# Will this change to a Trainium2 kernel pass its check?

The kernel runs 3 model parts in a row (siglip, confl, internlm) on the 8 cores of one Trainium2 chip. It is written with Tile and Bass and kept as a source tree under src/, which a build step joins into one file. The check builds it, runs it in the instruction-level simulator with the race detector on, and compares the outputs with a reference. The source before the change passes.

## The change

~~~diff
--- a/src/common/warm.py
+++ b/src/common/warm.py
@@ -2,6 +2,9 @@
     zeros = a["sel"][:, 0, 16:17].broadcast_to([128, 512])
     for _ in range(n):
         nc.tensor.matmul(a.f32(bank), a["ident"][:, :], zeros, start=True, stop=True, skip_group_check=True)
+def shift(nc, a, n, bank):
+    for _ in range(n):
+        nc.tensor.matmul(a.f32(bank, 1), a["ident"][:, :], a["sel"][:, 0, 16:17], start=True, stop=True, skip_group_check=True)
 def table(nc, a, func, i):
     nc.scalar.activation(a["junk"][0:1, i : i + 1], a["ident32"][0:1, 0:1], func)
 
--- a/src/internlm/mix.py
+++ b/src/internlm/mix.py
@@ -47,7 +47,7 @@
     t.wait_ge(*stream.at(plan.WO))
     t.wait_ge(s.free, ARRIVE)
     t.matmul(ps, a["ident"][:, :], columns(a)[:, 0, :], start=True, stop=False, skip_group_check=True)
-    warm(nc, a, 10, 1)
+    warm(nc, a, 15, 1)
     t.wait_ge(s.gat[0], ARRIVE * arrived)
     for k in range(16):
         r, g = divmod(k, 2)
--- a/src/schedule.py
+++ b/src/schedule.py
@@ -51,7 +51,6 @@
     sff.down(nc, a, s, stream, 1, {1: lambda: out(0, 1)})
     table(nc, a, ACT.Silu, 1)
     tables.turn(nc, a, s)
-    warm(nc, a, 3, 4)
     up1 = lambda h, hooks: ff.up(nc, a, s, stream, h, "f1", 10 + 4 * h, 3, C("b_f1up"), cplan.F1UP, hooks)
     down1 = lambda h, hooks: ff.down(nc, a, s, stream, h, "f1", 10 + 4 * h, (24 + 4 * h, 20 + 4 * h, 4), cplan.F1DOWN, hooks)
     up1(0, {2: lambda: take(1), 3: lambda: go(1, 1)})
@@ -74,7 +73,6 @@
     cqkv.project(nc, a, s, stream, 0, 4, C1)
     out(1, 2)
     cqkv.rotate(nc, a, s, 0)
-    warm(nc, a, 4, 5)
     cqkv.project(nc, a, s, stream, 1, 4, C1)
     table(nc, a, ACT.Exp, 2)
     cqkv.rotate(nc, a, s, 1)
--- a/src/siglip/attn.py
+++ b/src/siglip/attn.py
@@ -1,4 +1,5 @@
 from src.common import attention, gains, mlp
+from src.common.warm import shift
 from src.siglip import chain, ff, plan, qkv
 from src.siglip.config import D, DH
 def run(nc, a, s, stream):
@@ -6,6 +7,7 @@
     k = lambda hd: a["kT"][:, hd, :]
     v = lambda c, hd: a["V"][:, c, hd * DH : hd * DH + DH]
     mix = lambda hd, h: a["mixT"][0:DH, hd, h * 256 : h * 256 + 256]
+    shift(nc, a, 78, 2)
     for sem in (s.qk_dve, s.qk_act):
         nc.tensor.wait_ge(sem, 2)
     def fill():
~~~

## Review

The diff adds shift, 78 matmuls into bank 2 at the head of run in src/siglip/attn.py, before the waits on s.qk_dve and s.qk_act. Which reads and writes of PSUM banks surround that place, and what waits does run hold after it?

~~~text
$ cat -n src/siglip/attn.py | sed -n '1,60p'
1	from src.common import attention, gains, mlp
2	from src.siglip import chain, ff, plan, qkv
3	from src.siglip.config import D, DH
4	def run(nc, a, s, stream):
5	    q = lambda hd, t: a["qT"][:, hd, t * 128 : t * 128 + 128]
6	    k = lambda hd: a["kT"][:, hd, :]
7	    v = lambda c, hd: a["V"][:, c, hd * DH : hd * DH + DH]
8	    mix = lambda hd, h: a["mixT"][0:DH, hd, h * 256 : h * 256 + 256]
9	    for sem in (s.qk_dve, s.qk_act):
10	        nc.tensor.wait_ge(sem, 2)
11	    def fill():
12	        qkv.keys(nc, a, s, 1, (0, 1))
13	        qkv.keep_q(nc, a, s, 1)
14	    def values():
15	        nc.tensor.wait_ge(s.qk_dve, 4)
16	        for u in range(2):
17	            qkv.values(nc, a, s, u)
18	    def rest():
19	        for u in range(2, 4):
20	            qkv.values(nc, a, s, u)
21	        nc.tensor.wait_ge(s.v_act, 2)
22	        nc.tensor.wait_ge(s.v_dve, 2)
23	    half0 = project(nc, a, s, stream, 0)
24	    attention.run(nc, a, s, 0, q, k, v, mix, lambda hd: a["qkvb"][0:DH, 4 + hd : 5 + hd], DH, 0, fill, {0: [values], 1: [rest], 8: half0[0:3], 9: half0[3:6]})
25	    mlp.down(project(nc, a, s, stream, 1), {})
26	    chain.loaded(nc, s, stream)
27	    gains.keep(nc, a, s)
28	    nc.vector.wait_ge(*stream.at(plan.UP))
29	    gains.scale(nc, a, s, gains.M, lambda c: a["sg_up"][:, c, :], lambda c: a["sw_up"][:, c, :])
30	    chain.collect(nc, a, s, 0, lambda: ff.fold(nc, a, s, stream, (0, 1), False))
31	    ff.fold(nc, a, s, stream, (2, 3, 4), True)
32	def project(nc, a, s, stream, h):
33	    lhs = lambda m, u: a["mixT"][:, m, h * 256 + u * 128 : h * 256 + u * 128 + 128]
34	    ready = [(s.at_x, 2 * h + 1), (s.at_x, 2 * h + 2)]
35	    return mlp.steps(nc, a, s, h, (6 * h, 4 * h, 2 * h), D, lhs, [128, 128], a["sw_o"], ready, stream.at(plan.WO), (1, 4), banks=(2, 3, 0, 1))
~~~

Those lines show that run waits s.qk_dve and s.qk_act at 2 and later calls qkv.keys, keep_q and values, but they name no bank for them. Where over src/ are s.qk_dve, s.qk_act, warm, shift and the f32 accessor used or defined?

~~~text
$ grep -rnE 'qk_dve|qk_act|warm\(|import.*warm|def f32|qkv\.(keys|queries|project|keep)|"ident"\]|"sel"\]' src
src/schedule.py:8:from src.common.warm import table, warm
src/schedule.py:37:    warm(nc, a, 3, 2)
src/schedule.py:43:    warm(nc, a, 7, 2)
src/schedule.py:54:    warm(nc, a, 3, 4)
src/schedule.py:63:    warm(nc, a, 7, 0)
src/schedule.py:73:    warm(nc, a, 10, 0)
src/schedule.py:74:    cqkv.project(nc, a, s, stream, 0, 4, C1)
src/schedule.py:77:    warm(nc, a, 4, 5)
src/schedule.py:78:    cqkv.project(nc, a, s, stream, 1, 4, C1)
src/schedule.py:96:    warm(nc, a, 5, 2)
src/schedule.py:98:    warm(nc, a, 4, 2)
src/schedule.py:121:    warm(nc, a, 7, 2)
src/schedule.py:147:    warm(nc, a, 9, 0)
src/schedule.py:151:    iqkv.project(nc, a, s, 7)
src/internlm/mix.py:3:from src.common.warm import warm
src/internlm/mix.py:49:    t.matmul(ps, a["ident"][:, :], columns(a)[:, 0, :], start=True, stop=False, skip_group_check=True)
src/internlm/mix.py:50:    warm(nc, a, 10, 1)
src/internlm/scores.py:26:    t.transpose(a.b16(6, B), a["vT"][:, :], a["ident"][:, :]).then_inc(s.il_pe, 1)
src/internlm/scores.py:66:        d.tensor_scalar(a["idiag"][:, g, :], a["ident"][:, :], t[:, 8 + g : 9 + g], t[:, 6 + g : 7 + g], ALU.mult, ALU.mult)
src/internlm/scores.py:71:            i = nc.tensor.transpose(pt[:, x * 128 : x * 128 + 128], a["iPz"][:, g, x, :, :].rearrange("b z p -> b (z p)"), a["ident"][:, :])
src/internlm/keys.py:15:            x = t.transpose(ps[:, r * 128 : r * 128 + 128], raw[:, lo : lo + 128], a["ident"][:, :])
src/common/warm.py:1:def warm(nc, a, n, bank):
src/common/warm.py:2:    zeros = a["sel"][:, 0, 16:17].broadcast_to([128, 512])
src/common/warm.py:4:        nc.tensor.matmul(a.f32(bank), a["ident"][:, :], zeros, start=True, stop=True, skip_group_check=True)
src/common/arena.py:24:    def f32(self, i, n=512):
src/common/vectors.py:18:    t, one = nc.tensor, a["ident"][0:1, 0:1]
src/common/vectors.py:20:        t.matmul(ps, a["ident"][:, :], a["sel"][:, 0, 16:17].broadcast_to([128, vec.w]), start=True, stop=True, skip_group_check=True)
src/common/own.py:15:    return (a["selh"], a["selgh"]) if k in DIRECT[h] and k in HALVED else (a["sel"], a["selg"])
src/common/attention.py:33:    eng.tensor_scalar(a["inverse"][:, i % 3, :], a["ident"][:, :], sm[:, 2:3], None, ALU.mult).then_inc(s.at_p, 1)
src/common/sems.py:3:vec_in1 vec_in2 vec_in3 qk_pe qk_dve qk_act v_pe
src/confl/chain.py:17:        i = t.matmul(new[32 * g : 32 * g + 32, lo : lo + n], a["ident"][:, 32 * src : 32 * src + 32], y[:, first : first + n], start=True, stop=True, skip_group_check=True)
src/confl/tables.py:6:    v, cs, ident = nc.vector, a["cs"], a["ident"]
src/confl/tables.py:26:        x = t.transpose(a.b16(7)[:, n * 128 : n * 128 + 128], a["cexp"][:, n, :], a["ident"][:, :])
src/confl/attn.py:2:from src.common.warm import warm
src/confl/attn.py:15:    fill = lambda: (warm(nc, a, 5, attention.PV[0][0]), nc.tensor.wait_ge(s.rot_act, 4))
src/confl/conv.py:66:        nc.tensor.transpose(a.b16(2 + h, 256)[:, (t % 2) * 128 : (t % 2) * 128 + 128], a["cn"][:, t, :], a["ident"][:, :]).then_inc(s.cv_tr, 1)
src/confl/qkv.py:52:        x = t.transpose(a.b16(VT[h], 256)[:, u * 128 : u * 128 + 128], a["vraw"][:, h, u * 128 : u * 128 + 128], a["ident"][:, :])
src/siglip/start.py:22:    qkv.keys(nc, a, s, 0, range(4))
src/siglip/start.py:25:    qkv.keep_q(nc, a, s, 0)
src/siglip/start.py:26:    qkv.keys(nc, a, s, 1, (2, 3))
(49 lines in all)
~~~

The grep showed qkv.keys and keep_q called at src/siglip/start.py lines 22 to 26, and ident and sel as warm's operands. Hazard A: shift overwrites column 0 of bank 2 while keys or queries still lie there unread. Which order do the matmuls and evictions of src/siglip/start.py stand in?

~~~text
$ cat -n src/siglip/start.py | sed -n '1,40p'
1	from src.common import own
2	from src.siglip import entry, qkv
3	from src.siglip.config import W
4	def run(nc, a, s, stream, cols, columns, finish, small):
5	    for h in range(2):
6	        entry.statistics(nc, a, s, h)
7	    for h in range(2):
8	        own.average(nc, a, s, h, -1)
9	    columns()
10	    for h in range(2):
11	        entry.settle(nc, a, s, h)
12	        own.launch(nc, a, s, h, -1, W, h == 0)
13	    qkv.clear(nc, a, s)
14	    qkv.scale_k(nc, a, s, stream)
15	    for part in range(3):
16	        qkv.fold(nc, a, s, stream, part)
17	    qkv.scale(nc, a, s, stream, 0)
18	    finish()
19	    qkv.scale(nc, a, s, stream, 2)
20	    entry.residual(nc, a)
21	    qkv.biases(nc, a, s, cols)
22	    qkv.keys(nc, a, s, 0, range(4))
23	    qkv.order(nc, a, s, 0)
24	    small()
25	    qkv.keep_q(nc, a, s, 0)
26	    qkv.keys(nc, a, s, 1, (2, 3))
27	    qkv.keep_k(nc, a, s)
28	    qkv.order(nc, a, s, 1)
~~~

Hazard A still needs the banks of the siglip keys and queries, and the banks are not in the lines of the last grep. Which lines of src/siglip/qkv.py, called from run in src/siglip/attn.py, name banks, waits and increments?

~~~text
$ grep -rnE . src/siglip/qkv.py
1:from concourse import mybir
2:from src.common import tokens
3:from src.common.exchange import ARRIVE
4:from src.siglip import plan
5:from src.siglip.config import DH, HEADS, K, QKV, SCALE
6:ALU = mybir.AluOpType
7:ACT = mybir.ActivationFunctionType
8:BANKS = (4, 7, 5, 6)
9:V = (2, 4)
10:def clear(nc, a, s):
11:    for n in ("sw_o", "qT", "kT", "mixT"):
12:        x = nc.gpsimd.memset(a[n][64:128, :, :], 0.0)
13:        n in ("sw_o", "mixT") and x.then_inc(s.zero, 1)
14:FOLD = 3
15:def fold(nc, a, s, stream, part):
16:    t, w, ps, bias = nc.tensor, a["sw_qkv"], a.f32(FOLD, 6), a["biasA"]
17:    t.wait_ge(s.col_act, 1)
18:    t.wait_ge(*stream.at(plan.WQ + part))
19:    for hd in range(HEADS):
20:        out = ps[0:DH, 2 * part + hd : 2 * part + hd + 1]
21:        for c in range(K):
22:            x = t.matmul(out, w[:, part, c, hd * DH : hd * DH + DH], bias[:, c : c + 1], start=c == 0, stop=c == K - 1, skip_group_check=True)
23:    part == 2 and x.then_inc(s.fold_pe, 1)
24:def scale(nc, a, s, stream, i):
25:    nc.vector.wait_ge(s.col_act, 1)
26:    nc.vector.wait_ge(*stream.at(plan.WQ + i))
27:    gain = a["gainA"][:, :].unsqueeze(2).broadcast_to([128, K, QKV])
28:    nc.vector.tensor_tensor(a["sg_qkv"][:, i, :, :], a["sw_qkv"][:, i, :, :], gain, ALU.mult).then_inc(s.fold_w, 1)
29:def scale_k(nc, a, s, stream):
30:    nc.scalar.wait_ge(s.col_act, 1)
31:    nc.scalar.wait_ge(*stream.at(plan.WK))
32:    for c in range(K):
33:        x = nc.scalar.activation(a["sg_qkv"][:, 1, c, :], a["sw_qkv"][:, 1, c, :], ACT.Copy, scale=a["gainA"][:, c : c + 1])
34:    x.then_inc(s.fold_k, 1)
35:def biases(nc, a, s, cols):
36:    nc.vector.wait_ge(s.fold_pe, 1)
37:    nc.vector.tensor_tensor(a["qkvb"][0:DH, :], a.f32(FOLD, 6)[0:DH, :], cols[0:DH, 0:6], ALU.add).then_inc(s.fold_dve, 1)
38:def keys(nc, a, s, h, parts):
39:    t, hall, w = nc.tensor, a[f"hall{h}"], a["sg_qkv"]
40:    t.wait_ge(s.gat[h], ARRIVE)
(84 lines in all)
~~~

src/siglip/start.py showed keys 0 with all parts, small(), keys 1 with parts 2 and 3, and order at line 28; src/siglip/qkv.py showed BANKS 4, 7, 5, 6, values in 2 and 4, fold in bank 3. Which waits and readers do keys, keep and values have, and could anything be live in bank 2?

~~~text
$ cat -n src/siglip/qkv.py | sed -n '38,84p'
38	def keys(nc, a, s, h, parts):
39	    t, hall, w = nc.tensor, a[f"hall{h}"], a["sg_qkv"]
40	    t.wait_ge(s.gat[h], ARRIVE)
41	    for g in parts:
42	        i, hd = g // 2, g % 2
43	        t.wait_ge(*((s.fold_w, 1), (s.fold_k, 1))[i])
44	        if g == 3 and h == 0:
45	            t.wait_ge(s.own_dve[1], 2)
46	        if h and not i:
47	            t.wait_ge(s.qk_dve, hd + 1)
48	        ps = a.f32(BANKS[g])[0:DH, h * 256 : h * 256 + 256]
49	        for c in range(K):
50	            x = t.matmul(ps, w[:, i, c, hd * DH : hd * DH + DH], tokens.half(hall, c), start=c == 0, stop=c == K - 1, skip_group_check=True)
51	        x.then_inc(s.qk_pe, 1)
52	def keep_q(nc, a, s, h):
53	    nc.vector.wait_ge(s.zero, 2)
54	    nc.vector.wait_ge(s.fold_dve, 1)
55	    cols = slice(h * 256, h * 256 + 256)
56	    for hd in range(HEADS):
57	        nc.vector.wait_ge(s.qk_pe, 6 * h + hd + 1)
58	        ps, b = a.f32(BANKS[hd])[0:DH, cols], a["qkvb"][0:DH, hd : hd + 1]
59	        nc.vector.tensor_scalar(a["qT"][0:DH, hd, cols], ps, b, SCALE, ALU.add, ALU.mult).then_inc(s.qk_dve, 1)
60	def keep_k(nc, a, s):
61	    nc.scalar.wait_ge(s.zero, 2)
62	    nc.scalar.wait_ge(s.fold_dve, 1)
63	    for hd in range(HEADS):
64	        nc.scalar.wait_ge(s.qk_pe, 5 + hd)
65	        ps, b = a.f32(BANKS[2 + hd])[0:DH, :], a["qkvb"][0:DH, 2 + hd : 3 + hd]
66	        nc.scalar.activation(a["kT"][0:DH, hd, :], ps, ACT.Identity, bias=b).then_inc(s.qk_act, 1)
67	def order(nc, a, s, h):
68	    eng, sem = ((nc.scalar, s.h1_act), (nc.vector, s.h1_dve))[h]
69	    out = a["h1"][:, :, h * 256 : h * 256 + 256].rearrange("p c (u r i) -> p c u r i", u=2, r=8)
70	    src = a[f"hall{h}"][:, :, :].rearrange("p r (c u i) -> p c u r i", u=2, i=16)
71	    eng.wait_ge(s.gat[h], ARRIVE)
72	    (eng.tensor_copy if h else eng.copy)(out, src).then_inc(sem, 1)
73	def values(nc, a, s, u):
74	    t, h1, w, ps = nc.tensor, a["h1"], a["sg_qkv"], a.f32(V[u % 2], QKV)
75	    t.wait_ge(s.fold_w, 2)
76	    u % 2 or t.wait_ge(s.h1_dve if u else s.h1_act, 1)
77	    if u > 1:
78	        t.wait_ge((s.v_act, s.v_dve)[u % 2], 1)
79	    for c in range(K):
80	        x = t.matmul(ps, h1[:, c, u * 128 : u * 128 + 128], w[:, 2, c, :], start=c == 0, stop=c == K - 1)
81	    x.then_inc(s.v_pe, 1)
82	    eng, sem = ((nc.scalar, s.v_act), (nc.vector, s.v_dve))[u % 2]
83	    eng.wait_ge(s.v_pe, u + 1)
84	    (eng.tensor_copy if u % 2 else eng.copy)(a["V"][:, u, 0:QKV], ps).then_inc(sem, 1)
~~~

src/siglip/qkv.py showed siglip keys in banks 4 to 7 and values writing bank 2 from tensor at line 80, read by scalar at line 84, so bank 2's earlier tenant is still open. What does src/schedule.py run before attn.run, and what else stands around the removed warm at line 54 and line 77?

~~~text
$ cat -n src/schedule.py | sed -n '18,80p'
18	ACT = mybir.ActivationFunctionType
19	BF = mybir.dt.bfloat16
20	def blocks(nc, a, s, stream, vs, vc, full):
21	    S, C = (lambda n: a["vecS"][:, vs.col[n] :]), (lambda n: a["vecC"][:, vc.col[n] :])
22	    C1 = lambda n: C(n)[:, 0:1]
23	    key = lambda c: keys.chunk(nc, a, s, stream, c, (4, 7))
24	    got = lambda h, k, factor, seeded=False: chain.collect(nc, a, s, h, k, factor, seeded)
25	    take = lambda h: chain.handover(nc, a, s, h, 1, 288)
26	    go = lambda h, k: chain.settle(nc, a, s, h, k)
27	    out = lambda h, k: own.launch(nc, a, s, h, k, 256)
28	    keep = lambda h, k: own.save(nc, a, s, h, k, 256)
29	    sattn.run(nc, a, s, stream)
30	    table(nc, a, ACT.Gelu_apprx_tanh, 0)
31	    schain.settle(nc, a, s, 0)
32	    gains.add(nc, s, gains.M, (S("b_up")[:, 0:4], a.f32(7, 4)), (S("b_up")[0:26, 4:5], a.f32(7, 5)[0:26, 4:5]))
33	    own.launch(nc, a, s, 0, 0, 288)
34	    own.save(nc, a, s, 0, 0, 288)
35	    schain.collect(nc, a, s, 1)
36	    fold1 = ff.fold(nc, a, s, stream, "f1", gains.F1, 4, cplan.F1UP, C("b_f1up")[:, 0:4])
37	    warm(nc, a, 3, 2)
38	    schain.settle(nc, a, s, 1)
39	    own.launch(nc, a, s, 1, 0, 288)
40	    exchange.window(nc, s)
41	    own.save(nc, a, s, 1, 0, 288)
42	    fold1()
43	    warm(nc, a, 7, 2)
44	    up_bias = S("b_up")[:, 0:5]
45	    sff.up(nc, a, s, stream, 0, up_bias, {})
46	    tables.loaded(nc, s, stream)
47	    tables.expand(nc, a, s, stream, a["taps"])
48	    cqkv.clear(nc, a, s)
49	    sff.down(nc, a, s, stream, 0, {})
50	    sff.up(nc, a, s, stream, 1, up_bias, {3: lambda: take(0), 4: lambda: go(0, 1)})
51	    sff.down(nc, a, s, stream, 1, {1: lambda: out(0, 1)})
52	    table(nc, a, ACT.Silu, 1)
53	    tables.turn(nc, a, s)
54	    warm(nc, a, 3, 4)
55	    up1 = lambda h, hooks: ff.up(nc, a, s, stream, h, "f1", 10 + 4 * h, 3, C("b_f1up"), cplan.F1UP, hooks)
56	    down1 = lambda h, hooks: ff.down(nc, a, s, stream, h, "f1", 10 + 4 * h, (24 + 4 * h, 20 + 4 * h, 4), cplan.F1DOWN, hooks)
57	    up1(0, {2: lambda: take(1), 3: lambda: go(1, 1)})
58	    down1(0, {0: lambda: out(1, 1)})
59	    nc.tensor.wait_ge(s.tab_dve, 3)
60	    key(0)
61	    cqkv.fold(nc, a, s, stream, C("b_q")[:, 0:3])
62	    nc.tensor.wait_ge(s.up_act, 14)
63	    warm(nc, a, 7, 0)
64	    up1(1, {2: lambda: got(0, 2, 0.5), 3: lambda: go(0, 2)})
65	    down1(1, {})
66	    nc.gpsimd.wait_ge(s.sct[1][1], ARRIVE * 3)
67	    out(0, 2)
68	    own.seed(nc, a, s, 1, 2, 256)
69	    key(1)
70	    got(1, 2, 0.5, True)
71	    go(1, 2)
72	    nc.tensor.wait_ge(s.kt_act, 4)
73	    warm(nc, a, 10, 0)
74	    cqkv.project(nc, a, s, stream, 0, 4, C1)
75	    out(1, 2)
76	    cqkv.rotate(nc, a, s, 0)
77	    warm(nc, a, 4, 5)
78	    cqkv.project(nc, a, s, stream, 1, 4, C1)
79	    table(nc, a, ACT.Exp, 2)
80	    cqkv.rotate(nc, a, s, 1)
~~~

src/schedule.py line 29 shows attn.run first in blocks, so any writer of bank 2 before it lies in code called earlier, which these lines do not show. Hazard B: the removed warms at lines 54 and 77 gave values that some bank reader needs. Where are f32 and b16 banks named?

~~~text
$ grep -rnE '(f32|b16)\([^)]|def small|start\.run|vectors\.[a-z]+\(' src
src/prologue.py:11:    vectors.load(nc.sync, vs, a["rowS"], s.vec_in, slice(splan.FIRST))
src/prologue.py:18:    vectors.load(nc.sync, vs, a["rowS"], s.vec_in1, slice(splan.FIRST, None))
src/prologue.py:19:    vectors.load(nc.sync, vt, a["rowT"], s.vec_in3)
src/prologue.py:20:    vectors.load(nc.sync, vc, a["rowC"], s.vec_in2, slice(-cplan.PIDS))
src/prologue.py:21:    vectors.load(nc.scalar, vc, a["rowC"], s.vec_in2, slice(-cplan.PIDS, None))
src/prologue.py:26:    ps = a.f32(7, vs.w)
src/prologue.py:27:    vectors.columns(nc, a, vs, a["rowS"], ps, (s.vec_in, 16 * splan.FIRST), s.vec_pe, slice(0, 18))
src/prologue.py:31:def small(nc, a, s, stream, ins):
src/prologue.py:76:    ps = a.f32(7, vs.w)
src/prologue.py:78:    vectors.columns(nc, a, vs, a["rowS"], ps, (s.vec_in1, 16 * (len(vs.loads) - splan.FIRST)), s.vec_pe, slice(18, None))
src/prologue.py:79:    vectors.keep(nc, ps, a["vecS"][:, 0 : vs.w], (s.vec_pe, 2), s.vec_dve)
src/prologue.py:81:        ps = a.f32((2, 4)[i], vec.w)
src/prologue.py:82:        vectors.columns(nc, a, vec, a[row], ps, (sem, 16 * len(vec.loads)), s.vec_pe)
src/prologue.py:83:        vectors.keep(nc, ps, a[out][:, 0 : vec.w], (s.vec_pe, 3 + i), s.vec_dve)
src/schedule.py:32:    gains.add(nc, s, gains.M, (S("b_up")[:, 0:4], a.f32(7, 4)), (S("b_up")[0:26, 4:5], a.f32(7, 5)[0:26, 4:5]))
src/schedule.py:170:        start.run(nc, a, s, stream, a["vecS"][:, vs.col["b_q"] :], lambda: prologue.first_columns(nc, a, s, vs), lambda: prologue.columns(nc, a, s, vs, vt, vc),
src/internlm/mix.py:11:    nc.tensor.matmul(a.f32(2, 256), a["perm"][:, :], a["y1_1"][:, :], start=True, stop=True).then_inc(s.y2_pe, 1)
src/internlm/mix.py:13:    nc.scalar.copy(a["y2"][:, :], a.f32(2, 256)).then_inc(s.y2_act, 1)
src/internlm/mix.py:26:        ps, mine = a.f32(bank, 2 * n), slice(half * n, half * n + n)
src/internlm/mix.py:46:    t, ps = nc.tensor, a.f32(OUT, 256)
src/internlm/spread.py:20:    nc.tensor.matmul(a.f32(BANK, 1), a["gsum"][:, :], a["mv"][:, 1, 0:1], start=True, stop=True).then_inc(s.il_pe, 1)
src/internlm/spread.py:24:    v.tensor_scalar(tot[:, 1:2], a.f32(BANK, 1), -1.0 / 256, -EPS, ALU.mult, ALU.add)
src/internlm/scores.py:10:    t, ps = nc.tensor, a.f32(2, 256)
src/internlm/scores.py:26:    t.transpose(a.b16(6, B), a["vT"][:, :], a["ident"][:, :]).then_inc(s.il_pe, 1)
src/internlm/scores.py:28:    nc.scalar.copy(a["vN"][:, :], a.b16(6, B)).then_inc(s.il_act, 1)
src/internlm/scores.py:38:    return a.f32(3, 258).rearrange("p (g s) -> p g s", g=2)
src/internlm/scores.py:69:        pt = a.b16(bank, 256)
src/internlm/qkv.py:34:    nc.scalar.copy(a["vT"][:, :], a.f32(7, B)).then_inc(s.il_act, 1)
src/internlm/qkv.py:48:    turn(nc, a, by_group(a.f32(0, 2 * B)), by_group(a["it1"][:, :]), q).then_inc(s.il_dve, 1)
src/internlm/qkv.py:50:    turn(nc, a, a.f32(1, B), a["it2"][:, 0:B], a["rot"][:, :])
src/internlm/keys.py:9:        ps, n = a.b16(banks[i]), 2 * c + i
src/internlm/keys.py:19:        src = a.b16(banks[i]).rearrange("p (r b q) -> p b q r", r=GROUP, b=plan.KB)
src/common/warm.py:4:        nc.tensor.matmul(a.f32(bank), a["ident"][:, :], zeros, start=True, stop=True, skip_group_check=True)
src/common/arena.py:24:    def f32(self, i, n=512):
src/common/arena.py:26:    def b16(self, i, n=1024):
src/common/mlp.py:10:        ps = a.f32((n + m) % 2, 256)
src/common/mlp.py:35:        ps, on_dve = a.f32(bank, cols), q in dve
src/common/own.py:12:        return a.f32(h, W)
src/common/own.py:13:    return a.f32(BANK + h, W) if k in DIRECT[h] else a["xown"][:, h, 0:W]
src/common/own.py:21:    t, ps, direct = nc.tensor, a.f32(BANK + h, W), k in DIRECT[h]
(81 lines in all)
~~~

The grep shows src/prologue.py line 81 putting vector columns into banks 2 and 4 and line 83 keeping them out, a second tenant of bank 2 for hazard A, and src/internlm/qkv.py line 50 for the changed bank 1; src/internlm/mix.py lines 26 and 46 take banks that the listing does not number. Which vector owns bank 2, and does tensor wait for its keep?

~~~text
$ cat -n src/prologue.py | sed -n '24,86p'
24	    return here
25	def first_columns(nc, a, s, vs):
26	    ps = a.f32(7, vs.w)
27	    vectors.columns(nc, a, vs, a["rowS"], ps, (s.vec_in, 16 * splan.FIRST), s.vec_pe, slice(0, 18))
28	    nc.scalar.wait_ge(s.vec_pe, 1)
29	    nc.scalar.copy(a["biasA"][:, :], ps[:, 0:9])
30	    nc.scalar.copy(a["gainA"][:, :], ps[:, 9:18]).then_inc(s.col_act, 1)
31	def small(nc, a, s, stream, ins):
32	    for eng in (nc.scalar, nc.gpsimd):
33	        eng.wait_ge(s.gat[1], ARRIVE)
34	    gains.load(nc.gpsimd, a, s, ins)
35	    splan.load_rows(nc, a, stream, ins)
36	    cplan.load_rows(nc, a, stream, ins)
37	def bulk(nc, a, s, stream, ins, pid):
38	    wait = lambda sem, n: nc.sync.wait_ge(sem, ARRIVE * n)
39	    keys = lambda *r: iplan.keys(nc.sync, a, stream, ins, range(*r))
40	    values = lambda *r: iplan.values(nc.sync, a, stream, ins, range(*r))
41	    wait(s.gat[1], 1)
42	    splan.load_rest(nc, a, s, stream, ins)
43	    cplan.load_first(nc, a, stream, ins)
44	    cplan.load(nc, a, stream, ins, cplan.WO)
45	    cplan.load(nc, a, stream, ins, cplan.PW2)
46	    nc.sync.wait_ge(s.vec_pe, 4)
47	    nc.sync.wait_ge(s.window, 1)
48	    keys(0, 3)
49	    wait(s.sct[0][1], 2)
50	    cplan.load(nc, a, stream, ins, cplan.WQ)
51	    keys(3, 4)
52	    wait(s.sct[1][1], 2)
53	    keys(4, 5)
54	    keys(7, 8)
55	    wait(s.sct[0][1], 3)
56	    keys(5, 7)
57	    wait(s.gat[1], 4)
58	    cplan.load_gated(nc, a, s, ins, pid)
59	    iplan.weights(nc.sync, a, stream, ins)
60	    values(0, 2)
61	    cplan.load_norm(nc, a, s, ins)
62	    wait(s.gat[1], 5)
63	    cplan.load_last(nc.sync, a, stream, ins, cplan.F2UP)
64	    values(2, 3)
65	    wait(s.conv, 1)
66	    cplan.load_last(nc.sync, a, stream, ins, cplan.F2DOWN)
67	    wait(s.sct[1][1], 5)
68	    iplan.last(nc.sync, a, stream, ins)
69	    wait(s.gat[0], 6)
70	    values(3, 4)
71	    wait(s.sct[1][1], 6)
72	    values(4, 5)
73	    wait(s.gat[1], 7)
74	    values(5, 8)
75	def columns(nc, a, s, vs, vt, vc):
76	    ps = a.f32(7, vs.w)
77	    nc.tensor.wait_ge(s.col_act, 1)
78	    vectors.columns(nc, a, vs, a["rowS"], ps, (s.vec_in1, 16 * (len(vs.loads) - splan.FIRST)), s.vec_pe, slice(18, None))
79	    vectors.keep(nc, ps, a["vecS"][:, 0 : vs.w], (s.vec_pe, 2), s.vec_dve)
80	    for i, (vec, row, sem, out) in enumerate(((vt, "rowT", s.vec_in3, "taps"), (vc, "rowC", s.vec_in2, "vecC"))):
81	        ps = a.f32((2, 4)[i], vec.w)
82	        vectors.columns(nc, a, vec, a[row], ps, (sem, 16 * len(vec.loads)), s.vec_pe)
83	        vectors.keep(nc, ps, a[out][:, 0 : vec.w], (s.vec_pe, 3 + i), s.vec_dve)
84	    for eng in (nc.scalar, nc.vector, nc.tensor):
85	        eng.wait_ge(s.vec_dve, 3)
~~~

src/prologue.py lines 81 to 85 answer that taps go through bank 2 and tensor waits s.vec_dve at 3 after that, so this tenant is closed if each keep increments once. Does vec_dve have other increments, who writes sel or ident, and which banks do entry and own take inside start.run?

~~~text
$ grep -rnE 'vec_dve|BANK ?=|BANK,|then_inc\(sem|^def keep|"sel"|'"'"'sel'"'"'|sel =|ident =|a\.f32\(.*(entry|h\b)' src
src/prologue.py:79:    vectors.keep(nc, ps, a["vecS"][:, 0 : vs.w], (s.vec_pe, 2), s.vec_dve)
src/prologue.py:83:        vectors.keep(nc, ps, a[out][:, 0 : vec.w], (s.vec_pe, 3 + i), s.vec_dve)
src/prologue.py:85:        eng.wait_ge(s.vec_dve, 3)
src/internlm/mix.py:40:        copy(a["mixI"][:, :, mine], ps.rearrange("p (g b) -> p g b", g=2)).then_inc(sem, 1)
src/internlm/spread.py:6:BANK = 6
src/internlm/spread.py:20:    nc.tensor.matmul(a.f32(BANK, 1), a["gsum"][:, :], a["mv"][:, 1, 0:1], start=True, stop=True).then_inc(s.il_pe, 1)
src/internlm/spread.py:24:    v.tensor_scalar(tot[:, 1:2], a.f32(BANK, 1), -1.0 / 256, -EPS, ALU.mult, ALU.add)
src/common/warm.py:2:    zeros = a["sel"][:, 0, 16:17].broadcast_to([128, 512])
src/common/gains.py:10:def keep(nc, a, s):
src/common/consts.py:7:    ident, sel, gsum, selg, perm, fold = (a[n] for n in ("ident", "sel", "gsum", "selg", "perm", "fold"))
src/common/plan.py:15:    yield chain(0, 2176, ("ident", BF, 128, 128), ("sel", BF, 128, 2, 32), ("gsum", F, 128, 128), ("selg", BF, 4, 128),
src/common/vectors.py:16:        eng.dma_start(out=row[:, lo : lo + n], in_=ap.rearrange("(r n) -> r n", r=1)).then_inc(sem, 16)
src/common/vectors.py:20:        t.matmul(ps, a["ident"][:, :], a["sel"][:, 0, 16:17].broadcast_to([128, vec.w]), start=True, stop=True, skip_group_check=True)
src/common/vectors.py:24:    x.then_inc(sem, 1)
src/common/vectors.py:25:def keep(nc, ps, out, ready, sem):
src/common/vectors.py:27:    nc.vector.tensor_copy(out, ps).then_inc(sem, 1)
src/common/vectors.py:32:        eng.dma_start(out=out[32 * g : 32 * g + 32, :], in_=row.broadcast_to([32, W])).then_inc(sem, 16)
src/common/own.py:6:BANK = 5
src/common/own.py:12:        return a.f32(h, W)
src/common/own.py:13:    return a.f32(BANK + h, W) if k in DIRECT[h] else a["xown"][:, h, 0:W]
src/common/own.py:15:    return (a["selh"], a["selgh"]) if k in DIRECT[h] and k in HALVED else (a["sel"], a["selg"])
src/common/own.py:21:    t, ps, direct = nc.tensor, a.f32(BANK + h, W), k in DIRECT[h]
src/common/own.py:29:    t, ps, recv, sel = nc.tensor, a.f32(BANK + h, W), a[f"recv{h}"], ones(a, h, k)[0]
src/common/own.py:40:        v.scalar_tensor_tensor(x, a.f32(BANK + h, W), factor, x, ALU.mult, ALU.add)
src/common/attention.py:42:def keep(nc, a, s, n, i):
src/common/sems.py:4:v_act v_dve res_pe h1_act h1_dve vec_in cst_dve vec_pe vec_dve rot_pe rot_dve
src/confl/chain.py:9:    v, t, x, y, ps, new = nc.vector, nc.tensor, a["xown"][:, h, :], a[f"y0_{h}"], a.f32(own.BANK + h, Ws), a.f32(7, W)
src/confl/tables.py:6:    v, cs, ident = nc.vector, a["cs"], a["ident"]
src/confl/conv.py:25:            x = t.matmul(a.f32(GLU[h][i], 256), w[:, i, c, :], tokens.half(hall, c), start=c == 0, stop=c == K - 1)
src/confl/conv.py:28:    nc.scalar.activation(a["sig"][:, h, :], a.f32(GLU[h][1], 256), ACT.Sigmoid, bias=vec("b_gate")).then_inc(s.glu_act, 1)
src/confl/conv.py:31:    nc.vector.scalar_tensor_tensor(a["uT"][:, 7 + 256 * h : 263 + 256 * h], a.f32(GLU[h][0], 256), vec("b_u"), a["sig"][:, h, :], ALU.add, ALU.mult).then_inc(s.glu_dve, 1)
src/siglip/qkv.py:48:        ps = a.f32(BANKS[g])[0:DH, h * 256 : h * 256 + 256]
src/siglip/qkv.py:52:def keep_q(nc, a, s, h):
src/siglip/qkv.py:60:def keep_k(nc, a, s):
src/siglip/qkv.py:72:    (eng.tensor_copy if h else eng.copy)(out, src).then_inc(sem, 1)
src/siglip/qkv.py:84:    (eng.tensor_copy if u % 2 else eng.copy)(a["V"][:, u, 0:QKV], ps).then_inc(sem, 1)
src/siglip/entry.py:12:        i = nc.tensor.matmul(a.f32(h, W)[32 * g : 32 * g + 32, :], a["ident"][r, r], a["x64"][r, W * g : W * g + W], start=True, stop=True, skip_group_check=True)
src/siglip/entry.py:16:    own.rows(nc, a, s, h, a.f32(h, W))
src/siglip/entry.py:21:        nc.vector.tensor_copy(a["xown"][:, h, 0:W], a.f32(h, W))
~~~

vec_dve is incremented at src/prologue.py lines 79 and 83 through src/common/vectors.py line 27, once per keep, so three keeps close taps; entry takes banks 0 and 1, own 5 and 6 by its BANK + h and also f32(h, W) at src/common/own.py line 12. Hazard C: the five added matmuls into bank 1 in src/internlm/mix.py meet a live bank 1. Who reads or writes bank 1 there, and what is tensor's wait?

~~~text
$ cat -n src/internlm/mix.py | sed -n '1,66p'
1	from src.common import exchange, mlp, outputs
2	from src.common.exchange import ARRIVE
3	from src.common.warm import warm
4	from src.internlm import plan
5	from src.internlm.config import B
6	BANKS = (7, 4)
7	OUT = 0
8	def residual(nc, a, s):
9	    mlp.free(nc, s, 2)
10	    nc.tensor.wait_ge(s.y_dve, 3)
11	    nc.tensor.matmul(a.f32(2, 256), a["perm"][:, :], a["y1_1"][:, :], start=True, stop=True).then_inc(s.y2_pe, 1)
12	    nc.scalar.wait_ge(s.y2_pe, 1)
13	    nc.scalar.copy(a["y2"][:, :], a.f32(2, 256)).then_inc(s.y2_act, 1)
14	    s.pieces[2] = (s.y2_act, 1)
15	def columns(a):
16	    return a["recv1"][:, 0:1, 0:256]
17	def scatter(nc, a, s):
18	    nc.gpsimd.wait_ge(s.y2_act, 1)
19	    exchange.scatter(nc, s, columns(a), a["y2"][:, :].unsqueeze(1), s.free)
20	def values(nc, a, s, stream):
21	    t, n = nc.tensor, B // 2
22	    t.wait_ge(s.il_dve, 7)
23	    t.wait_ge(s.il_act, 5)
24	    weights = a["iPT"][:, :, :, :, :].rearrange("p g n x z -> p n x z g")
25	    for half, bank in enumerate(BANKS):
26	        ps, mine = a.f32(bank, 2 * n), slice(half * n, half * n + n)
27	        out = ps.rearrange("p (g b) -> p b g", g=2)
28	        t.matmul(ps.rearrange("p (g b) -> p g b", g=2), a["vN"][:, :], a["idiag"][:, :, mine], start=True, stop=False, skip_group_check=True)
29	        for b in range(half * n, half * n + n, 2):
30	            part, c = divmod(b, plan.VB)
31	            if b % plan.KB == 0:
32	                for which in (0, 100):
33	                    t.wait_ge(*stream.at(plan.VAL[b // plan.KB] + which))
34	            for i in range(2):
35	                last = b % n == n - 2 and i == 1
36	                x = t.matmul(out[:, b % n : b % n + 2, :], a[f"v{part}"][:, c // 2, i, :], weights[:, b // 2, i, :, :], start=False, stop=last, skip_group_check=True)
37	        x.then_inc(s.il_pe, 1)
38	        eng, copy, sem = ((nc.vector, nc.vector.tensor_copy, s.il_dve), (nc.scalar, nc.scalar.copy, s.il_act))[half]
39	        eng.wait_ge(s.il_pe, 9 + half)
40	        copy(a["mixI"][:, :, mine], ps.rearrange("p (g b) -> p g b", g=2)).then_inc(sem, 1)
41	def gather(nc, a, s):
42	    nc.gpsimd.wait_ge(s.il_dve, 8)
43	    nc.gpsimd.wait_ge(s.il_act, 6)
44	    exchange.gather(nc, s, a["hall0"][:, :, 0:256], a["mixI"][:, :, :].rearrange("p g b -> p (g b)"), s.gat[0])
45	def project(nc, a, s, stream, arrived):
46	    t, ps = nc.tensor, a.f32(OUT, 256)
47	    t.wait_ge(*stream.at(plan.WO))
48	    t.wait_ge(s.free, ARRIVE)
49	    t.matmul(ps, a["ident"][:, :], columns(a)[:, 0, :], start=True, stop=False, skip_group_check=True)
50	    warm(nc, a, 10, 1)
51	    t.wait_ge(s.gat[0], ARRIVE * arrived)
52	    for k in range(16):
53	        r, g = divmod(k, 2)
54	        x = t.matmul(ps, a["hall0"][:, r, g * 128 : g * 128 + 128], a["iw_o"][:, k, :], start=False, stop=k == 15, skip_group_check=True)
55	    x.then_inc(s.il_pe, 1)
56	    nc.vector.wait_ge(s.il_pe, 11)
57	    nc.vector.tensor_copy(a["y2o"][:, :], ps).then_inc(s.il_dve, 1)
58	    nc.gpsimd.wait_ge(s.il_dve, 9)
59	    outputs.send_columns(nc, s, a["y2all"], a["y2o"][:, :], s.last)
~~~

src/internlm/mix.py shows BANKS 7 and 4, OUT 0, and no access to bank 1 but the warm at line 50; the waits at lines 22 and 23 precede it. Hazard C still turns on src/internlm/scores.py, whose line 69 takes an unnamed bank. Does it use bank 1, and do il_dve 7 and il_act 5 cover its readers?

~~~text
$ cat -n src/internlm/scores.py | sed -n '5,80p'
5	ALU = mybir.AluOpType
6	ACT = mybir.ActivationFunctionType
7	AX = mybir.AxisListType
8	LATE = 96
9	def cached(nc, a, s, hook):
10	    t, ps = nc.tensor, a.f32(2, 256)
11	    out = ps.rearrange("p (g b) -> p b g", g=2)
12	    for bank in (2, 3):
13	        mlp.free(nc, s, bank)
14	    t.wait_ge(s.il_dve, 2)
15	    for b in range(B):
16	        if b == LATE:
17	            t.wait_ge(s.il_dve, 3)
18	            for g in range(2):
19	                x = t.matmul(fresh(a)[:, g : g + 1], a["prod"][:, g * B : g * B + B], a["ones"][:, 0:1], start=True, stop=True, skip_group_check=True)
20	            x.then_inc(s.il_pe, 1)
21	        x = t.matmul(out[:, b, :], a["kTc"][:, b, :], a["qI"][:, b, :], start=b == 0, stop=b == B - 1, skip_group_check=True)
22	    x.then_inc(s.il_pe, 1)
23	    nc.scalar.wait_ge(s.il_pe, 6)
24	    nc.scalar.copy(a["sT"][:, :], ps).then_inc(s.il_act, 1)
25	    t.wait_ge(s.il_act, 1)
26	    t.transpose(a.b16(6, B), a["vT"][:, :], a["ident"][:, :]).then_inc(s.il_pe, 1)
27	    nc.scalar.wait_ge(s.il_pe, 7)
28	    nc.scalar.copy(a["vN"][:, :], a.b16(6, B)).then_inc(s.il_act, 1)
29	    t.wait_ge(s.il_act, 2)
30	    t.wait_ge(s.il_new, 1)
31	    for g in range(2):
32	        x = t.transpose(rows(a)[:, g, 0:128], a["sT"][:, g * 128 : g * 128 + 128], a["ident32"][:, :])
33	    x.then_inc(s.il_pe, 1)
34	    hook()
35	def fresh(a):
36	    return a.bank[1][:, 256:258]
37	def rows(a):
38	    return a.f32(3, 258).rearrange("p (g s) -> p g s", g=2)
39	def softmax(nc, a, s, gap):
40	    v, sc = rows(a), nc.scalar
41	    d, m, t, r, scale = nc.vector, a["im"], a["isum"], a["rms"][:, 0:1], a["rscale"][:, 0:1]
42	    d.wait_ge(s.rms, ARRIVE)
43	    d.tensor_scalar(scale, r, SCALE, None, ALU.mult)
44	    d.wait_ge(s.il_pe, 5)
45	    d.tensor_scalar(v[:, :, 128], fresh(a), r, None, ALU.mult).then_inc(s.il_new, 1)
46	    d.wait_ge(s.il_pe, 8)
47	    d.tensor_reduce(m[:, 0:2], v, AX.X, ALU.max)
48	    d.drain()
49	    d.tensor_scalar(m[:, 2:4], m[:, 0:2], scale, -1.0, ALU.mult, ALU.mult).then_inc(s.il_dve, 1)
50	    sc.wait_ge(s.il_dve, 4)
51	    for g in range(2):
52	        x = sc.activation(a["iP"][:, g, :], v[:, g, :], ACT.Exp, bias=m[:, 2 + g : 3 + g], scale=scale, accum_out=t[:, g : g + 1])
53	    x.then_inc(s.il_act, 1)
54	    gap()
55	    d.wait_ge(s.il_act, 4)
56	    d.reciprocal(t[:, 6:8], t[:, 0:2])
57	    d.drain()
58	    p = a["iP"][:, :, 0:128].rearrange("b g (p x) -> b g x p", x=2)
59	    for g in range(2):
60	        for z in range(2):
61	            x = d.tensor_scalar(a["iPz"][:, g, :, z, :], p[:, g], t[:, 6 + g : 7 + g], a["parity"][:, z : z + 1], ALU.mult, ALU.mult)
62	        x.then_inc(s.il_dve, 1)
63	    d.tensor_scalar(t[:, 8:10], a["iP"][:, :, 128], r, None, ALU.mult)
64	    d.drain()
65	    for g in range(2):
66	        d.tensor_scalar(a["idiag"][:, g, :], a["ident"][:, :], t[:, 8 + g : 9 + g], t[:, 6 + g : 7 + g], ALU.mult, ALU.mult)
67	    for g, (bank, eng, done) in enumerate(((4, d, s.il_dve), (6, sc, s.il_act))):
68	        nc.tensor.wait_ge(s.il_dve, 5 + g)
69	        pt = a.b16(bank, 256)
70	        for x in range(2):
71	            i = nc.tensor.transpose(pt[:, x * 128 : x * 128 + 128], a["iPz"][:, g, x, :, :].rearrange("b z p -> b (z p)"), a["ident"][:, :])
72	        i.then_inc(s.il_pt, 1)
73	        eng.wait_ge(s.il_pt, g + 1)
74	        src, out = pt.rearrange("p (x n z) -> p n x z", x=2, z=2), a["iPT"][:, g, :, :, :]
75	        (eng.copy if g else eng.tensor_copy)(out, src).then_inc(done, 1)
~~~

src/internlm/scores.py does use bank 1, in fresh at line 36; vector reads it at line 45 and increments s.il_new, tensor waits for it at line 30. Still open: other direct bank accesses, and who needed the removed warms' values in banks 4 and 5. Which lines name bank[, bank lists, il_new, or confl qkv's psum tiles?

~~~text
$ grep -rnE '\.bank\b|il_new|BANKS|banks=|^(Q|V|VT|GLU|PV|S|OUT|ROT|FOLD|BANK|TURN|PS)[A-Z_]* = |ps = a\.f32|out=a\.f32' src
src/prologue.py:26:    ps = a.f32(7, vs.w)
src/prologue.py:76:    ps = a.f32(7, vs.w)
src/prologue.py:81:        ps = a.f32((2, 4)[i], vec.w)
src/internlm/mix.py:6:BANKS = (7, 4)
src/internlm/mix.py:7:OUT = 0
src/internlm/mix.py:25:    for half, bank in enumerate(BANKS):
src/internlm/spread.py:6:BANK = 6
src/internlm/plan.py:2:VAL = range(50, 58)
src/internlm/scores.py:30:    t.wait_ge(s.il_new, 1)
src/internlm/scores.py:36:    return a.bank[1][:, 256:258]
src/internlm/scores.py:45:    d.tensor_scalar(v[:, :, 128], fresh(a), r, None, ALU.mult).then_inc(s.il_new, 1)
src/internlm/qkv.py:7:OUT = ((0, 0), (0, B), (1, 0), (7, 0))
src/internlm/qkv.py:31:            x = t.matmul(a.bank[bank][:, lo : lo + B], w, tokens.tile(a["hall1"], c, 1), start=c == 0, stop=c == K - 1)
src/common/arena.py:4:SIZE = {BF16: 2, F32: 4}
src/common/arena.py:5:BANKS = 8
src/common/arena.py:12:        self.bank = [nc.alloc_psum_tensor(f"bank{i}", [128, 512], F32) for i in range(BANKS)]
src/common/arena.py:21:        return [self.t[n][(slice(None),) * len(self.t[n].shape)] for n in names] + [self.bank[b][:, :] for b in banks]
src/common/arena.py:25:        return self.bank[i][:, 0:n]
src/common/arena.py:27:        return self.bank[i][:, :].bitcast(BF16)[:, 0:n]
src/common/split.py:5:VECS = """siglip_b_q siglip_b_k siglip_b_v siglip_b_up confl_b_f1up confl_b_q confl_b_k confl_b_v confl_g_dw
src/common/mlp.py:10:        ps = a.f32((n + m) % 2, 256)
src/common/mlp.py:25:def steps(nc, a, s, h, n, D, lhs, sizes, w, ready, loaded, dve=(), later=None, banks=(2, 3)):
src/common/plan.py:3:SLAB = 208896
src/common/own.py:6:BANK = 5
src/common/own.py:17:    return a.bank[BANK + h][:, 500:502]
src/common/attention.py:6:SCORES = (0, 1, 3)
src/common/attention.py:7:PV = ((2, 2), (4, 7))
src/common/attention.py:49:    return a.bank[PV[i // 4][i % 2]][lo : lo + dh, col : col + 256]
src/common/sems.py:6:cv_act window nb_pe nb_dve ns_dve sent sent0 il_rms il_new il_pt norm_in2 y2_pe y2_act kt_pe kt_act il_pe il_dve il_act il_sq fold_dve il_fold
src/confl/attn.py:24:    return mlp.steps(nc, a, s, h, pieces, D, lhs, [128], a["cw_o"], [(s.at_x, outs + 2 * h + 2)], stream.at(plan.WO), (1, 3), banks=(2, 3, 0, 1))
src/confl/conv.py:10:GLU = ((0, 1), (2, 3))
src/confl/conv.py:72:    mlp.down(mlp.steps(nc, a, s, h, pieces, D, lhs, [128], a["cw_pw2"], [(s.cv_act, 2 - h)], stream.at(plan.PW2), (1, 3), banks=CV), hooks)
src/confl/qkv.py:10:SWAPPED = (3, 5)
src/build.py:13:SRC = Path(__file__).resolve().parent
src/siglip/config.py:3:SCALE = 0.11785113
src/siglip/attn.py:35:    return mlp.steps(nc, a, s, h, (6 * h, 4 * h, 2 * h), D, lhs, [128, 128], a["sw_o"], ready, stream.at(plan.WO), (1, 4), banks=(2, 3, 0, 1))
src/siglip/qkv.py:8:BANKS = (4, 7, 5, 6)
src/siglip/qkv.py:9:V = (2, 4)
src/siglip/qkv.py:14:FOLD = 3
src/siglip/qkv.py:48:        ps = a.f32(BANKS[g])[0:DH, h * 256 : h * 256 + 256]
(42 lines in all)
~~~

The last lines show the one direct bank[1] slice outside src/internlm/qkv.py is fresh at src/internlm/scores.py line 36, whose reader is covered by s.il_new; they do not show each confl qkv tile, so the removed warms stay partly open. Does the check on the changed kernel find any fault?

## Verdict

1. The change adds 78 one-column matmuls on bank 2 at the head of run in src/siglip/attn.py, five more warm matmuls on bank 1 at src/internlm/mix.py line 50, and removes the warms on banks 4 and 5.
2. Bank 2, earlier tenant: src/prologue.py lines 81 to 83 put the taps vector there and vector copies it out; line 85 makes tensor wait for s.vec_dve at 3. That semaphore is passed to keep at lines 79 and 83 and rises once per keep (src/common/vectors.py line 27). Siglip keys use banks 4 to 7, fold 3, entry 0 and 1; own names 5 and 6, and f32(h, W) at src/common/own.py line 12.
3. Bank 2, later tenant: values (src/siglip/qkv.py line 80) is tensor work after shift, starts with start=True, and its reader waits for s.v_pe. Shift raises no semaphore.
4. Operands: src/common/vectors.py line 20 already uses ident and the same sel column on tensor.
5. Bank 1: vector reads fresh at src/internlm/scores.py line 45 and raises s.il_new; tensor waits at line 30. The tile at src/internlm/qkv.py line 50 has a reader that was not opened; tensor's later wait for s.il_dve at 7 (mix.py line 22) likely covers it.
6. Removed warms raise no semaphore. A later read of words that they alone wrote in banks 4 or 5 was not excluded by lines; it stays open but is unlikely.
7. The bank 2 overwrite weighs most and is closed, so the kernel likely passes.

Forecast: passes.

## The check

~~~text
tile_stack_siglip_confl_internlm.py: 42 modules, 1670 lines
Relative error of output 0 in the simulator: 3.753e-03
Relative error of output 1 in the simulator: 5.231e-03
Relative error of output 2 in the simulator: 6.570e-03
1 passed
~~~

## What the pass rests on

The check passed, with no fault printed. The last lines left the confl tiles of banks 4 and 5 unlisted, and the pass shows none failing. The bank choice of shift bears most: src/siglip/qkv.py lines 65 and 66 let scalar read banks 5 and 6 late. Does src/schedule.py put any tensor wait between start.run and blocks?

~~~text
$ cat -n src/schedule.py | sed -n '150,185p'
150	    iqkv.rotate(nc, a, s)
151	    scores.cached(nc, a, s, lambda: (own.seed(nc, a, s, 0, 5, 256), own.total(nc, a, s, 0, 5, 256)))
152	    scores.softmax(nc, a, s, lambda: own.add(nc, a, s, 0, 5, 256, 0.5))
153	    outputs.arrived(nc.scalar, s.yout1, 1)
154	    nc.scalar.nop().then_inc(s.fin1, 1)
155	def run(tc, ins, outs):
156	    nc = tc.nc
157	    ins = {n: t[(slice(None),) * len(t.shape)] for n, t in ins.items()}
158	    a = Arena(nc, plan.SLAB)
159	    for table in plan.tables():
160	        a.place(table)
161	    s, stream = Sems(tc), Stream(tc)
162	    vs, vc, vt = vectors.Vectors(), vectors.Vectors(), vectors.Vectors()
163	    rows = (outs[0], outs[1][0:256, :], outs[1][256:512, :])
164	    full = [nc.dram_tensor(f"full{i}", list(o.shape), BF) for i, o in enumerate(rows)]
165	    done = {(s.fin, 1): [full[0][:, :]], (s.fin1, 1): [full[2][:, :]], (s.fin3, 1): [full[1][:, :]], (s.fin2, 1): a.listed(None, range(8))}
166	    with tc.tile_critical(name="layers", done=done):
167	        pid = prologue.first(nc, a, s, stream, ins, vs, vc, vt)
168	        start.run(nc, a, s, stream, a["vecS"][:, vs.col["b_q"] :], lambda: prologue.first_columns(nc, a, s, vs), lambda: prologue.columns(nc, a, s, vs, vt, vc),
169	                  lambda: prologue.small(nc, a, s, stream, ins))
170	        prologue.bulk(nc, a, s, stream, ins, pid)
171	        blocks(nc, a, s, stream, vs, vc, full)
172	        tail(nc, a, s, full)
173	        own.rows(nc, a, s, 0, own.place(a, 0, 5, 256))
174	        mix.values(nc, a, s, stream)
175	        mix.gather(nc, a, s)
176	        own.average(nc, a, s, 0, 5)
177	        chain.final(nc, a, s, 0, 5)
178	        nc.gpsimd.wait_ge(s.y_dve, 4)
179	        outputs.send(nc, s, s.yout2, (full[1], a["y1_0"][:, :], 0))
180	        outputs.arrived(nc.scalar, s.yout2, 1)
181	        nc.scalar.nop().then_inc(s.fin3, 1)
182	        mix.project(nc, a, s, stream, 7)
183	        outputs.arrived(nc.sync, s.yout0, 2)
184	        nc.sync.nop().then_inc(s.fin, 1)
185	        exchange.sent(nc, s)
~~~

The lines show prologue.bulk between start.run and blocks at lines 168 to 171, and bulk holds only sync waits and loads in what was printed, so no tensor wait was seen there. Does moving shift from bank 2 to bank 6, whose reader is keep_k, make the check fail?

The choice of bank 2 guards shift, because shift stands ahead of tensor's waits for s.qk_dve and s.qk_act in src/siglip/attn.py. Bank 2 is free there, since tensor waited for the taps copy at src/prologue.py line 85. Bank 6 is not: its last keys are written just before shift, and scalar reads them at src/siglip/qkv.py line 66 with only the later s.qk_act wait to hold tensor back. Shift on bank 6 should overwrite column 0 with no order against that read, a data race.

~~~diff
--- a/src/siglip/attn.py
+++ b/src/siglip/attn.py
@@ -7,7 +7,7 @@
     k = lambda hd: a["kT"][:, hd, :]
     v = lambda c, hd: a["V"][:, c, hd * DH : hd * DH + DH]
     mix = lambda hd, h: a["mixT"][0:DH, hd, h * 256 : h * 256 + 256]
-    shift(nc, a, 78, 2)
+    shift(nc, a, 78, 6)
     for sem in (s.qk_dve, s.qk_act):
         nc.tensor.wait_ge(sem, 2)
     def fill():
~~~

The race detector should report a RaceCondition on bank6 between the matmul of shift on tensor and the activation of keep_k on scalar at src/siglip/qkv.py line 66.

~~~text
tile_stack_siglip_confl_internlm.py: 42 modules, 1670 lines
E   concourse.bass_interp.WorkerRaceCondition: Worker process crashed during simulation: 1 (exit code 1), 2 (exit code 1), 3 (exit code 1), 4 (exit code 1), 5 (exit code 1), 6 (exit code 1), 7 (exit code 1), 8 (exit code 1)
E   Worker 1 raised bass_rust.PsumBankConflict: PSUM bank conflict (core 0): Activation READ(bank6) and the earlier PE WRITE(bank6) both use PSUM bank 6, partitions 0-31, and nothing orders them: the earlier instruction is PE instruction #257 and engine Activation is only synchronized with PE instructions through #202. Two engines may not access one 2048-byte PSUM bank within the same 32-partition quadrant at the same time, reads included and whether or not their bytes overlap (here partitions 0-127 on PE and 0-71 on Activation): the bank is one single-ported RAM per partition and the hardware does not arbitrate. On trn2 the NEFF runs to completion and NRT reports TRAINIUM_NC_ERROR_TYPE_PSUM_COLLISION (NRT_EXEC_COMPLETED_WITH_ERR, code 1004), a colliding read can return corrupted data and a colliding Activation or DVE write is mostly dropped; measured for every pairing of a PE write, an Activation read or write and a DVE read or write in one block, clean across quadrants and across banks. Order the two with a semaphore wait, or put them on different banks. (neuron-cc's scheduler fenc
E   Prior Instruction I-784 :  PE Matmult out=[dt.float32@bank6_set:[[512, 128], [1, 1]]] in=[dt.bfloat16@timed_kernel/sel_95_set+16:[[64, 128], [1, 1]], dt.bfloat16@timed_kernel/ident_94_set:[[128, 128], [1, 128]]] start_tensor_calc=True stop_tensor_calc=True tile_size=(128, 128) tile_position=(0, 0)  layer=timed_kernel
E   Current Instruction I-620 : ACT Activation wait:S[qk_pe]>=6 out=[dt.bfloat16@timed_kernel/kT_143_set+512:[[1024, 72], [1, 512]]] in=[dt.float32@bank6_set:[[512, 72], [1, 512]], dt.float32@timed_kernel/qkvb_112_set+3:[[6, 72], [1, 1]], 1, 0] func=ActivationFunctionType.Identity  update:S[qk_act]++1 layer=timed_kernel
E   Prior WRITE AP: PhysicalAccessPattern(ap=[[512, 128], [1, 1]], offset=0, dtype=dt.float32, dynamic_ap_info=None, memref='bank6', memsetref='bank6_set', shape_register=None, bass_ap=None)
E   Current READ AP: PhysicalAccessPattern(ap=[[512, 72], [1, 512]], offset=0, dtype=dt.float32, dynamic_ap_info=None, memref='bank6', memsetref='bank6_set', shape_register=None, bass_ap=None)
E   Prior Instruction Traceback:
E     File "test_sim_stack_siglip_confl_internlm.py", line 1161, in test_tile_stack_siglip_confl_internlm
E       _rtest()
E     File "test_sim_stack_siglip_confl_internlm.py", line 867, in test_tile_stack_siglip_confl_internlm
E       _ret = tile_stack_siglip_confl_internlm_kernel(tc, ins, outs)
E     File "src/main.py:6, in tile_stack_siglip_confl_internlm_kernel
E       schedule__run(tc, ins, outs)
E     File "src/schedule.py:171, in schedule__run
E       schedule__blocks(nc, a, s, stream, vs, vc, full)
E     File "src/schedule.py:29, in schedule__blocks
E       siglip_attn__run(nc, a, s, stream)
E     File "src/siglip/attn.py:10, in siglip_attn__run
E       common_warm__shift(nc, a, 78, 6)
E     File "src/common/warm.py:7, in common_warm__shift
E       nc.tensor.matmul(a.f32(bank, 1), a["ident"][:, :], a["sel"][:, 0, 16:17], start=True, stop=True, skip_group_check=True)
E   Current Instruction Traceback:
E     File "test_sim_stack_siglip_confl_internlm.py", line 1161, in test_tile_stack_siglip_confl_internlm
E       _rtest()
E     File "test_sim_stack_siglip_confl_internlm.py", line 867, in test_tile_stack_siglip_confl_internlm
E       _ret = tile_stack_siglip_confl_internlm_kernel(tc, ins, outs)
E     File "src/main.py:6, in tile_stack_siglip_confl_internlm_kernel
E       schedule__run(tc, ins, outs)
E     File "src/schedule.py:168, in schedule__run
E       siglip_start__run(nc, a, s, stream, a["vecS"][:, vs.col["b_q"] :], lambda: prologue__first_columns(nc, a, s, vs), lambda: prologue__columns(nc, a, s, vs, vt, vc),
E     File "src/siglip/start.py:27, in siglip_start__run
E       siglip_qkv__keep_k(nc, a, s)
E     File "src/siglip/qkv.py:66, in siglip_qkv__keep_k
E       nc.scalar.activation(a["kT"][0:siglip_config__DH, hd, :], ps, siglip_qkv__ACT.Identity, bias=b).then_inc(s.qk_act, 1)
E   (The other workers' errors are in this exception's `raised`, and on stderr.)
1 failed
~~~

## Why

Shift stands ahead of tensor's waits for s.qk_dve and s.qk_act in src/siglip/attn.py, yet the kernel passed with it on bank 2. The taps vector went through that bank, vector copied it out, and tensor waits for s.vec_dve at 3 in src/prologue.py line 85. With only the bank changed to 6, the check failed with PsumBankConflict: nothing orders shift's matmul and keep_k's read at src/siglip/qkv.py line 66. This bears out the bank choice; no run removed the s.vec_dve wait or tried the other edits alone, so their shares are not isolated.

In these runs, shift's matmuls ahead of the s.qk_act wait failed on bank 6, whose keys keep_k had yet to read, and held on bank 2, whose taps copy tensor had already waited for.

Read before the verdict: src/siglip/attn.py:1-60, src/siglip/start.py:1-40, src/siglip/qkv.py:38-84, src/schedule.py:18-80, src/prologue.py:24-86, src/internlm/mix.py:1-66, src/internlm/scores.py:5-80.
